# Will this change to a Trainium2 kernel pass its check?

The kernel runs 3 model parts in a row (internvit, dcn, santa) on the 8 cores of one Trainium2 chip. It is written with Tile and Bass and kept as a source tree under src/, which a build step joins into one file. The check builds it, runs it in the instruction-level simulator with the race detector on, and compares the outputs with a reference. The source before the change passes.

## The change

~~~diff
--- a/src/common/exchange.py
+++ b/src/common/exchange.py
@@ -3,36 +3,45 @@
 from concourse import mybir
 from concourse.replica_groups import get_cc_xor_peer_info, get_hbm_peer
 from src.common.types import CORES, GROUPS
+class Group:
+    def __init__(self, sem):
+        self.sem, self.broadcasts, self.single, self.sources = sem, 0, Counter(), []
 class Line:
     def __init__(self, tc, cc):
-        self.tc, self.cc, self.used, self.sent, self.sources = tc, cc, 0, None, []
-        self.broadcasts, self.single = 0, Counter()
+        self.tc, self.cc, self.used = tc, cc, 0
+        self.keep_count()
     def _sem(self):
         self.used += 1
         return self.cc.sems[self.used - 1]
     def keep_count(self):
-        self.sent = self._sem()
+        before, self.sent = getattr(self, "sent", None), Group(self._sem())
+        return before
+    def settle(self, group=None):
+        g = group or self.sent
+        if g.single:
+            for arm in self.tc.SwitchCoreId([mybir.EngineType.Pool], n=128):
+                self.cc.wait_inc(g.sem, g.broadcasts + g.single[arm.logical], acquire_for_writing=g.sources, block_collective=True)
+        else:
+            self.cc.wait_inc(g.sem, g.broadcasts, acquire_for_writing=g.sources, block_collective=True)
+        g.broadcasts, g.single, g.sources = 0, Counter(), []
     def _broadcast(self, out, mine, **pattern):
-        sem = self._sem()
-        if self.sent:
-            self.broadcasts += self.tc.nc.gpsimd.remote_dma_broadcast_local_sem_inc
-            self.sources.append(mine)
-        return sem, self.cc.remote_dma_broadcast_einops(out, mine, remote_sem=sem, local_sem=self.sent, **pattern)
+        sem, g = self._sem(), self.sent
+        g.broadcasts += self.tc.nc.gpsimd.remote_dma_broadcast_local_sem_inc
+        g.sources.append(mine)
+        return sem, self.cc.remote_dma_broadcast_einops(out, mine, remote_sem=sem, local_sem=g.sem, **pattern)
     def _single(self, arm, to, out, mine, sem):
-        if self.sent:
-            self.single[arm] += bin(to["dma_engine_mask"]).count("1")
-        self.cc.remote_dma(out, mine, remote_sem=sem, local_sem=self.sent, **to)
-    def gather(self, out, mine, pattern, **wait):
+        g = self.sent
+        g.single[arm] += bin(to["dma_engine_mask"]).count("1")
+        self.cc.remote_dma(out, mine, remote_sem=sem, local_sem=g.sem, **to)
+    def gather(self, out, mine, pattern):
         sem, inc = self._broadcast(out[:], mine[:], repeat=pattern)
-        self.cc.wait_inc(sem, inc, acquire=[out[:]], **wait)
-    def meet(self, flags, flag):
-        self.gather(flags, flag, "R p c -> S p R c", block_collective=True)
+        self.cc.wait_inc(sem, inc, acquire=[out[:]])
     def swap(self, out, mine, pattern):
         sem, inc = self._broadcast(out[:], mine[:], rearrange=pattern)
         self.cc.wait_inc(sem, inc, acquire=[out[:]])
     def to_sibling(self, out, mine):
         sem = self._sem()
-        self.sources += [mine] if self.sent else []
+        self.sent.sources.append(mine)
         for arm in self.tc.SwitchCoreId([mybir.EngineType.Pool], n=128):
             peer = get_hbm_peer(arm.pa)
             to = dict(pid=peer.peer_pid, routing_id=peer.peer_routing_id, dma_engine_mask=peer.peer_dma_mask)
@@ -40,7 +49,7 @@
         self.cc.wait_inc(sem, 16, acquire=[out])
     def to_first(self, *items):
         sem = self._sem()
-        self.sources += [mine for _, mine, _ in items] if self.sent else []
+        self.sent.sources += [mine for _, mine, _ in items]
         route = lambda core, rank, node: get_cc_xor_peer_info(core, rank, node_id_4=node)
         total = sum(bin(route(r, r, 0).peer_dma_mask).count("1") for r in range(1, CORES))
         for arm in self.tc.SwitchCoreId([mybir.EngineType.Pool], n=128):
@@ -52,9 +61,6 @@
                     self._single(arm.logical, to, slot(rank), mine, sem)
             else:
                 self.cc.wait_inc(sem, total * len(items), acquire=[every[:] for _, _, every in items])
-    def finish(self):
-        for arm in self.tc.SwitchCoreId([mybir.EngineType.Pool], n=128):
-            self.cc.wait_inc(self.sent, self.broadcasts + self.single[arm.logical], acquire_for_writing=self.sources, block_collective=True)
 class Exchange:
     def __init__(self, k):
         self.k = k
--- a/src/dcn/cross1.py
+++ b/src/dcn/cross1.py
@@ -63,7 +63,7 @@
         for step in (a.turn, a.statistics, a.keep):
             step()
         out, _ = share(k, f, d.parts[1], pp[1:3])
-        done = down(k, f, m, pp[3], None, range(11, 13))
+        done = down(k, f, m, pp[3], None, range(11, 14))
         out, shared = share(k, f, d.parts[2], pp[1:3], *out)
         f.finish(done, m.hid, pp[3], k.stream.slot("down2"), k.stream.slot("down3"))
         for o in out[2:]:
@@ -76,11 +76,12 @@
     b = Second(k, d, d.parts[1], pp[0][:, 0, :], pp[0][:, 1, :], pp[3][:, 0, :])
     c = Second(k, d, d.parts[2], pp[1][:, 0, :], pp[1][:, 1, :], pp[3][:, 1, :])
     with k.flows.section("dcn_others") as f:
-        k.stream.issue(f, "sd3", share_b(k, f, m, pp[3]))
+        share_b(k, f, m, pp[3])
         turned = turn_own(k, f, m.y0A, m.y0rA, s.every0["A"], pp[1][:, 1, :])
         b.within(f).product()
         b.total()
         b.hidden()
+        k.stream.issue(f, "sd3", b.summed)
         c.within(f).product()
         for mark in (b.z, b.summed):
             f.finish(mark, pp[0])
--- a/src/dcn/finish.py
+++ b/src/dcn/finish.py
@@ -36,7 +36,7 @@
         bank = [pp[0][:, i, 0:P].bitcast(BF16).rearrange("p (m q) -> p m q", m=2) for i in range(2)]
         ready = normalize(k, f, d, p)
         made = [deep(k, f, d, p, b, pp[1][:, b, :], ready) for b in range(2)]
-        done = down(k, f, m, pp[3], None, range(13, 16))
+        done = down(k, f, m, pp[3], None, range(14, 16))
         f.finish(done, m.hid, pp[3], k.stream.slot("down3"))
         for b, (m, z) in enumerate(made):
             f.pe.wait(m)
--- a/src/dcn/plan.py
+++ b/src/dcn/plan.py
@@ -8,13 +8,11 @@
     **parts("x1", lambda n, b: [2, 8 * n], F32, 57344, 63488, 62464),
     **parts("x1h", lambda n, b: [2, 8 * n], BF16, 65536, 66304, 67072),
     **parts("h1", lambda n, b: [2, 8 * n], BF16, 67584, 68352, 44544),
-    "flag": ([1], F32, 69120),
     "gn": ([256], BF16, 69632),
     "bn": ([256], BF16, 70144),
     "bd3": ([256], BF16, 70656),
     "pk2": ([128], BF16, 72192),
     "cols2": ([47], F32, 72448),
-    "flags": ([8, 1], F32, 76256),
     **parts("stall", lambda n, b: [8, b, 6], F32, 76512, 76896, 73152),
     "st3": ([2, 6], F32, 77280),
     **parts("st", lambda n, b: [b, 6], F32, 77376, 77440, 77344),
@@ -22,11 +20,13 @@
     **parts("rs", lambda n, b: [b], F32, 77568, 77600, 77792),
     "bc0": ([2], F32, 77728),
     **parts("h2all", lambda n, b: [8, 8 * n], BF16, 79872, 82944, 86016),
+    "d2gotA": ([8, 192], BF16, 82944),
 }
+OVER_WO = parts("x1all", lambda n, b: [8, 2, 8 * n], BF16, 0, 6144, 12288)
 OVER_UP = {
-    **parts("x1all", lambda n, b: [8, 2, 8 * n], BF16, 0, 6144, 12288),
-    **parts("d2got", lambda n, b: [8, 8 * n], BF16, 16384, 19456, 22528),
-    **parts("d2p", lambda n, b: [8, 8 * n], BF16, 24576, 27648, 30720),
+    "d2gotB": ([8, 192], BF16, 0),
+    "d2gotC": ([8, 128], BF16, 3072),
+    **parts("d2p", lambda n, b: [8, 8 * n], BF16, 5120, 8192, 11264),
 }
 OVER_C0 = {
     **parts("x2", lambda n, b: [2, 8 * n], F32, 0, 1536, 3072),
@@ -37,6 +37,6 @@
     **parts("y1", lambda n, b: [b, 256], BF16, 40960, 41984, 43008),
     **parts("h2", lambda n, b: [8 * n], BF16, 43520, 43904, 44288),
     "xpC": ([1, 256], F32, 63488),
-    "y1T": ([2, 192], BF16, 49152),
+    "y1T": ([2, 192], BF16, 71168),
 }
 
--- a/src/internvit/attend.py
+++ b/src/internvit/attend.py
@@ -81,7 +81,7 @@
         for to, part in pieces:
             ins = nc.vector.tensor_mul(to, part(mix), part(rc))
         self.mixfree[s % 2] = f.dve.tick(ins)
-    def stage(self, f, s, ahead, before=None, between=None):
+    def stage(self, f, s, ahead, before=None, between=None, late=0):
         if before is not None:
             self.invert(f, s - 1, 0)
         for kb in range(cfg.KB):
@@ -91,7 +91,7 @@
                 self.invert(f, s - 1, 1)
             if ahead and kb in UNITS_AT:
                 self.max_unit(f, s + 1, UNITS_AT.index(kb))
-            if before is not None and kb == 0:
+            if before is not None and kb == late:
                 self.divide(f, s - 1, before)
             for work in (between or {}).get(kb, ()):
                 work()
--- a/src/internvit/half_b.py
+++ b/src/internvit/half_b.py
@@ -21,14 +21,15 @@
         banks = [pair[:, 0, 0:256].rearrange("p (k q) -> p k q", k=4) for pair in (pp[0], pp[3])]
         f.dve.wait(xb)
         half = lambda i: [lambda: a.project(banks[i], range(4 * i, 4 * i + 4)), lambda: a.residual(range(4 * i, 4 * i + 4))]
-        att.stage(f, 3, False, v.mixb, {2: half(0), 4: half(1), 7: [a.mean]})
-        a.center()
+        att.stage(f, 3, False, v.mixb, {0: half(0), 2: half(1), 5: [a.mean, a.center], 7: [a.variance]}, 1)
         att.invert(f, 3, 0)
-        a.variance(lambda: att.invert(f, 3, 1))
+        att.invert(f, 3, 1)
+        a.finish()
         att.divide(f, 3, v.mixb)
-        k.stream.issue(f, "su3", f.pe.tick(warm(k, pp[3][:, 0, :], 96)))
-        a.finish()
         a.carry()
+        k.stream.issue(f, "su3", att.mixfree[1])
+        warm(k, pp[3][:, 0, :], 48)
+        f.pe.tick(warm(k, pp[3][:, 0, :], 1))
         f.finish(att.mixfree[1], v.mixb, v.rc, pp[1])
         f.finish(att.exps[att.blocks - 1], pp[2])
         f.finish(a.projected, k.stream.slot("wo0"), k.stream.slot("wo1"))
--- a/src/internvit/mlp.py
+++ b/src/internvit/mlp.py
@@ -48,9 +48,6 @@
         f.finish(done, m.hid, pp[3], k.stream.slot("down0"), k.stream.slot("down1"))
         f.finish(up.done[3], m.hB, *(k.stream.slot(f"up{j}") for j in range(4)))
         f.finish(up.out[3], m.hid, k.late.cols, pp[0], pp[1])
-def used_up(k, flag):
-    with k.flows.section("vit_used_up") as f:
-        f.finish(f.pool.tick(k.nc.gpsimd.memset(flag[:], 1.0)), flag)
 def share_a(k, f, m, pair, done, carried):
     nc = k.nc
     out = pair[:].rearrange("p b (m q) -> p (b m) q", m=4)
@@ -78,7 +75,6 @@
         act.append(f.act.tick(ins))
     f.finish(dve[1], m.cB, pair, k.late.cols)
     f.finish(act[1], m.sB, pair, k.late.cols)
-    return dve[0]
 def total_a(k, m):
     with k.flows.section("vit_total_A") as f:
         for p, q in PARTS.items():
--- a/src/internvit/plan.py
+++ b/src/internvit/plan.py
@@ -55,9 +55,9 @@
     "y0AB": ([8, 24], BF16, 59776),
     "y0AC": ([8, 16], BF16, 60160),
     "y0A": ([8, 64], BF16, 60416),
-    "y0rA": ([512], BF16, 59392),
+    "y0rA": ([512], BF16, 61440),
     "y0B": ([8, 64], BF16, 60416),
-    "y0rB": ([512], BF16, 61440),
+    "y0rB": ([512], BF16, 59392),
     "hB": ([2, 8, 64], BF16, 67584),
     "ob": ([8], F32, 77664),
     "db": ([8], F32, 77696),
--- a/src/santa/plan.py
+++ b/src/santa/plan.py
@@ -9,22 +9,23 @@
     "bd": ([256], BF16, 72640),
 }
 OVER_Y = {"every0A": ([8, 512], BF16, 0)}
-OVER_UP = {
+OVER_X1 = {
     "yall": ([8, 2, 192], BF16, 0),
     "every1B": ([8, 2, 256], BF16, 6144),
-    "st3all": ([8, 2, 6], F32, 16384),
-    "mv": ([2, 2], F32, 16768),
-    "rs": ([2], F32, 16800),
-    "every1C": ([8, 1, 256], BF16, 16896),
-    "tt": ([4, 192], F32, 24576),
-    "hid": ([8, 192], BF16, 27648),
-    "res": ([2, 192], BF16, 30720),
+}
+OVER_UP = {
+    "every1C": ([8, 1, 256], BF16, 0),
+    "hid": ([8, 192], BF16, 8192),
+    "res": ([2, 192], BF16, 13760),
+    "st3all": ([8, 2, 6], F32, 13312),
+    "mv": ([2, 2], F32, 13696),
+    "rs": ([2], F32, 13728),
 }
 OVER_SLOTS = {
     6: {"got0": ([8, 192], BF16, 0), "got1": ([8, 192], BF16, 3072)},
     7: {"every0B": ([8, 512], BF16, 0)},
     8: {"h": ([16, 192], BF16, 0)},
     11: {"every1A": ([8, 2, 256], BF16, 0)},
-    12: {f"every2{h}{i}": ([8, 128], BF16, 2048 * (2 * "ab".index(h) + i)) for h in "ab" for i in range(2)},
+    12: {"tt": ([4, 192], F32, 0)} | {f"every2{h}{i}": ([8, 128], BF16, 2048 * (2 * "ab".index(h) + i)) for h in "ab" for i in range(2)},
 }
 
--- a/src/schedule.py
+++ b/src/schedule.py
@@ -17,24 +17,24 @@
     ln1.padding(k, v)
     with k.x.line(SEMS, [t[:] for t in tiles]) as line:
         internvit(k, line, v, m, d, s, att)
-        tokens(k, line, m, d, s, dcn(k, line, m, d, s))
+        tokens(k, line, m, d, s, *dcn(k, line, m, d, s))
 def internvit(k, line, v, m, d, s, att):
     ln1.statistics(k, v, lambda f, *ready: qkv.prepare(k, f, v, *ready))
     line.gather(v.srall[0 : ln1.ROWS], v.sr[0 : ln1.ROWS], "R p c -> S p R c")
     enter.run(k, v, att)
     enter.to_owners(line, v.mixa, v.gotA)
+    line.settle()
     half_b.run(k, v, m, att)
+    line.to_sibling(m.hA[:, 1], m.hA[:, 0])
     enter.to_owners(line, v.mixb, v.gotB)
-    line.to_sibling(m.hA[:, 1], m.hA[:, 0])
     vmlp.first(k, v, m, lambda f: weights.fold(k, f), lambda f: small_loads(k, f, d, s))
     line.to_sibling(m.hB[:, 1], m.hB[:, 0])
+    line.settle()
     line.to_sibling(m.gA[:], m.sA[:])
     vmlp.second_up(k, m)
     vmlp.total_a(k, m)
     for p in d.parts:
         line.gather(p.yT, getattr(m, "y0A" + p.name), "R p j q -> S p R j q")
-    vmlp.used_up(k, d.flag)
-    line.meet(d.flags, d.flag)
 def dcn(k, line, m, d, s):
     a, b, c = d.parts
     x1 = lambda p: line.gather(p.x1all, p.x1h, "R p m c -> S p R m c")
@@ -48,12 +48,12 @@
     finish.run_a(k, d, m, s)
     line.gather(s.st3all[0 : a.rows], d.st3[0 : a.rows], "R p b c -> S p R b c")
     line.gather(s.yall, d.y1T, "R p m t -> S p R m t")
+    tokens_sent = line.keep_count()
     d2(c)
-    line.keep_count()
     others = cross1.others(k, d, m, s)
     line.to_sibling(m.gB[:], m.sB[:])
     h2(b)
-    return others
+    return others, tokens_sent
 def small_loads(k, f, d, s):
     b_down = k.ins[santa.N + "b_down"]
     weights.load_columns(k, f, d)
@@ -65,10 +65,11 @@
 def own_rows(s, m, half):
     every = s.every0[half]
     return lambda r: every[:, r], getattr(m, "y0r" + half)[:], every
-def tokens(k, line, m, d, s, others):
+def tokens(k, line, m, d, s, others, sent):
     a, b, c = d.parts
     smlp.run_up(k, s, *others)
     line.gather(c.h2all, c.h2, "R p c -> S p R c")
+    line.settle(sent)
     for p in (b, c):
         line.gather(p.stall[0 : p.rows], p.st[0 : p.rows], "R p b c -> S p R b c")
     line.to_first(rows(s, a), own_rows(s, m, "A"))
@@ -90,5 +91,5 @@
         y2 = ((s.every2a[i], P, s.y2a[i]), (s.every2b[i], 64, s.y2b[i]))
         line.to_first(*((lambda r, e=every, n=n: e[0:n, r], y[0:n], every) for every, n, y in y2))
         store(k, s, f"2.{i}")
-    line.finish()
+    line.settle()
 
--- a/src/setup.py
+++ b/src/setup.py
@@ -8,7 +8,7 @@
 from src.internvit import plan as vplan
 from src.santa import config as santa
 from src.santa import plan as splan
-SLOTS = [*range(19), 0, 1, 9]
+SLOTS = [*range(19), 2, 3, 9]
 def setup(k):
     sem, ins = k.tc.alloc_semaphore, k.ins
     some = lambda name, n: [sem(f"{name}{i}") for i in range(n)]
@@ -17,8 +17,8 @@
     k.stream.plan(vit.loads(ins) + dcn.loads(ins) + santa.loads(ins), SLOTS)
     place, over = k.arena.place, k.arena.over_slots
     v, m, d, s = place("vit", vplan.ENTER), place("mlp", vplan.MLP), place("dcn", dplan.PLACES), place("santa", splan.PLACES)
-    more = [(d, place("dcn2", dplan.LATER)), (d, over("dcn3", dplan.OVER_UP, 2, 4)), (d, over("dcn4", dplan.OVER_C0, 10))]
-    more += [(s, place("santa2", splan.OVER_Y)), (s, over("santa3", splan.OVER_UP, 2, 4))]
+    more = [(d, place("dcn2", dplan.LATER)), (d, over("dcn3", dplan.OVER_UP, 4, 2)), (d, over("dcn4", dplan.OVER_C0, 10)), (d, over("dcn5", dplan.OVER_WO, 0, 2))]
+    more += [(s, place("santa2", splan.OVER_Y)), (s, over("santa3", splan.OVER_UP, 4, 2)), (s, over("santa4", splan.OVER_X1, 0, 2))]
     more += [(s, over(f"santa_{n}", places, n)) for n, places in splan.OVER_SLOTS.items()]
     for layer, tensors in more:
         vars(layer).update(vars(tensors))
@@ -32,5 +32,5 @@
     return v, m, d, s
 def arrivals(v, m, d, s):
     parts = [getattr(p, n) for n in ("yT", "x1all", "d2got", "stall", "h2all") for p in d.parts]
-    return [v.srall, v.gotA, v.gotB, *(getattr(m, n + h) for n in "hg" for h in "AB"), d.flags, *parts, s.st3all, s.yall, *s.every0.values(), *s.every1.values(), s.got0, s.got1, *s.every2a, *s.every2b]
+    return [v.srall, v.gotA, v.gotB, *(getattr(m, n + h) for n in "hg" for h in "AB"), *parts, s.st3all, s.yall, *s.every0.values(), *s.every1.values(), s.got0, s.got1, *s.every2a, *s.every2b]
 
~~~

## Review

The diff moves the completion count of sends in src/common/exchange.py to Group and settle, drops the flag meeting, and changes src/schedule.py to settle at several places. This look at src/schedule.py asks in which order the sections and exchanges run, and which exchanges lie between the old meet and the arrivals in the reused weight slots.

~~~text
$ cat -n src/schedule.py | sed -n '14,93p'
14	    v, m, d, s = setup(k)
15	    pp, tiles = k.arena.pp, arrivals(v, m, d, s)
16	    att = Attend(k, v, (pp[0], pp[3]), [pp[2][:, i, :] for i in range(2)], [pp[1][:, i, :] for i in range(2)])
17	    ln1.padding(k, v)
18	    with k.x.line(SEMS, [t[:] for t in tiles]) as line:
19	        internvit(k, line, v, m, d, s, att)
20	        tokens(k, line, m, d, s, dcn(k, line, m, d, s))
21	def internvit(k, line, v, m, d, s, att):
22	    ln1.statistics(k, v, lambda f, *ready: qkv.prepare(k, f, v, *ready))
23	    line.gather(v.srall[0 : ln1.ROWS], v.sr[0 : ln1.ROWS], "R p c -> S p R c")
24	    enter.run(k, v, att)
25	    enter.to_owners(line, v.mixa, v.gotA)
26	    half_b.run(k, v, m, att)
27	    enter.to_owners(line, v.mixb, v.gotB)
28	    line.to_sibling(m.hA[:, 1], m.hA[:, 0])
29	    vmlp.first(k, v, m, lambda f: weights.fold(k, f), lambda f: small_loads(k, f, d, s))
30	    line.to_sibling(m.hB[:, 1], m.hB[:, 0])
31	    line.to_sibling(m.gA[:], m.sA[:])
32	    vmlp.second_up(k, m)
33	    vmlp.total_a(k, m)
34	    for p in d.parts:
35	        line.gather(p.yT, getattr(m, "y0A" + p.name), "R p j q -> S p R j q")
36	    vmlp.used_up(k, d.flag)
37	    line.meet(d.flags, d.flag)
38	def dcn(k, line, m, d, s):
39	    a, b, c = d.parts
40	    x1 = lambda p: line.gather(p.x1all, p.x1h, "R p m c -> S p R m c")
41	    d2 = lambda p: line.swap(p.d2got, p.d2p, "R p s c -> s p R c")
42	    st = lambda p: line.gather(p.stall[0 : p.rows], p.st[0 : p.rows], "R p b c -> S p R b c")
43	    h2 = lambda p: line.gather(p.h2all, p.h2, "R p c -> S p R c")
44	    cross0.run(k, d)
45	    x1(a), d2(a), x1(b)
46	    cross1.run_a(k, d, m)
47	    h2(a), st(a), x1(c), d2(b)
48	    finish.run_a(k, d, m, s)
49	    line.gather(s.st3all[0 : a.rows], d.st3[0 : a.rows], "R p b c -> S p R b c")
50	    line.gather(s.yall, d.y1T, "R p m t -> S p R m t")
51	    d2(c)
52	    line.keep_count()
53	    others = cross1.others(k, d, m, s)
54	    line.to_sibling(m.gB[:], m.sB[:])
55	    h2(b)
56	    return others
57	def small_loads(k, f, d, s):
58	    b_down = k.ins[santa.N + "b_down"]
59	    weights.load_columns(k, f, d)
60	    own = [(s.bd[:, P * i : P * i + P], b_down[bass.ds(k.spid * P + 1024 * i, P)]) for i in range(2)]
61	    f.finish(weights.load_rows(k, f, d, *own), s.bd)
62	def rows(s, p):
63	    every = s.every1[p.name]
64	    return lambda r: every[0 : p.rows, r], p.y1[0 : p.rows], every
65	def own_rows(s, m, half):
66	    every = s.every0[half]
67	    return lambda r: every[:, r], getattr(m, "y0r" + half)[:], every
68	def tokens(k, line, m, d, s, others):
69	    a, b, c = d.parts
70	    smlp.run_up(k, s, *others)
71	    line.gather(c.h2all, c.h2, "R p c -> S p R c")
72	    for p in (b, c):
73	        line.gather(p.stall[0 : p.rows], p.st[0 : p.rows], "R p b c -> S p R b c")
74	    line.to_first(rows(s, a), own_rows(s, m, "A"))
75	    vmlp.total_b(k, m)
76	    smlp.own_rows(k, s, m)
77	    line.to_first(own_rows(s, m, "B"))
78	    for what in ("1A", "0A", "0B"):
79	        store(k, s, what)
80	    smlp.run_down(k, s)
81	    line.swap(s.got0, s.part0, "R p s t -> s p R t")
82	    line.swap(s.got1, s.part1, "R p s t -> s p R t")
83	    finish.run_others(k, d, s)
84	    k.apid = k.nc.scalar.partition_id()
85	    for p in (c, b):
86	        line.to_first(rows(s, p))
87	        store(k, s, "1" + p.name)
88	    for i in range(2):
89	        reduce(k, s, i)
90	        y2 = ((s.every2a[i], P, s.y2a[i]), (s.every2b[i], 64, s.y2b[i]))
91	        line.to_first(*((lambda r, e=every, n=n: e[0:n, r], y[0:n], every) for every, n, y in y2))
92	        store(k, s, f"2.{i}")
93	    line.finish()
~~~

It showed the flag meeting at line 37 behind the y0A gathers, with x1, d2 and h2 exchanges following from line 45. The diff places dcn3 and santa3 by over_slots on slots 4 and 5, dcn5 and santa4 on slots 0 and 1. Where are over_slots, the slots and stream.issue defined, and which lines issue loads or finish slots?

~~~text
$ grep -rnE 'over_slots|SLOTS|stream\.(issue|slot|plan|need|wait)|def (issue|slot|plan|place|share_b|turn_own|loads)\b' src
src/internvit/config.py:12:def loads(ins):
src/internvit/mlp.py:18:                f.finish(o, v.gotB, k.stream.slot("wo0"), k.stream.slot("wo1"))
src/internvit/mlp.py:31:        f.finish(up.done[3], m.hA, *(k.stream.slot(f"up{j}") for j in range(4)))
src/internvit/mlp.py:39:        f.finish(done, m.hid, *(k.stream.slot(f"down{j}") for j in range(4)))
src/internvit/mlp.py:48:        f.finish(done, m.hid, pp[3], k.stream.slot("down0"), k.stream.slot("down1"))
src/internvit/mlp.py:49:        f.finish(up.done[3], m.hB, *(k.stream.slot(f"up{j}") for j in range(4)))
src/internvit/mlp.py:67:def share_b(k, f, m, pair):
src/internvit/mlp.py:88:        k.stream.issue(f, "sd1", ins)
src/internvit/half_b.py:29:        k.stream.issue(f, "su3", f.pe.tick(warm(k, pp[3][:, 0, :], 96)))
src/internvit/half_b.py:34:        f.finish(a.projected, k.stream.slot("wo0"), k.stream.slot("wo1"))
src/internvit/enter.py:10:        k.stream.issue(f, "d1")
src/internvit/enter.py:54:        k.stream.issue(f, "su0", att.mixfree[1])
src/dcn/config.py:4:def loads(ins):
src/dcn/rows.py:2:def turn_own(k, f, y, rows, every, bank, *free):
src/dcn/cross0.py:68:        f.finish(z0, k.stream.slot("c0"))
src/dcn/cross0.py:69:        f.finish(z1, k.stream.slot("d1"))
src/dcn/cross0.py:74:        f.finish(shared, k.stream.slot("d23"), k.c.ident)
src/dcn/finish.py:30:    f.finish(z, p.h2all, d.bn, d.bd3, k.c.ident, k.stream.slot("d23"))
src/dcn/finish.py:40:        f.finish(done, m.hid, pp[3], k.stream.slot("down3"))
src/dcn/finish.py:53:        f.finish(z, p.h2all, d.bn, d.bd3, k.stream.slot("d23"))
src/dcn/weights.py:9:        f.finish(m, k.stream.slot(key))
src/dcn/cross1.py:20:        f.finish(self.z, p.x1all, k.stream.slot("c1"))
src/dcn/cross1.py:68:        f.finish(done, m.hid, pp[3], k.stream.slot("down2"), k.stream.slot("down3"))
src/dcn/cross1.py:73:        f.finish(shared, k.stream.slot("d23"), k.c.ident)
src/dcn/cross1.py:79:        k.stream.issue(f, "sd3", share_b(k, f, m, pp[3]))
src/common/arena.py:4:SLOTS, SLOT_BYTES = 15, 8192
src/common/arena.py:6:LATE_SLOTS, LATE_AT = 4, 8192
src/common/arena.py:8:CONST_AT = RING_AT + SLOTS * SLOT_BYTES
src/common/arena.py:20:        self.ring = [self._at(f"ring{i}", [SLOT_BYTES // 2], BF16, RING_AT + i * SLOT_BYTES) for i in range(SLOTS)]
src/common/arena.py:21:        self.ring += [self._at(f"ring{SLOTS + i}", [SLOT_BYTES // 2], BF16, WORK_AT + LATE_AT + i * SLOT_BYTES) for i in range(LATE_SLOTS)]
src/common/arena.py:23:    def over_slots(self, layer, places, slot, n=1):
src/common/arena.py:27:    def place(self, layer, places, area=WORK_AT, limit=WORK_BYTES):
src/common/stream.py:7:    def plan(self, loads, slots):
src/common/stream.py:11:    def slot(self, key):
src/common/stream.py:19:    def issue(self, flow, upto, credit=None):
src/setup.py:11:SLOTS = [*range(19), 0, 1, 9]
src/setup.py:17:    k.stream.plan(vit.loads(ins) + dcn.loads(ins) + santa.loads(ins), SLOTS)
src/setup.py:18:    place, over = k.arena.place, k.arena.over_slots
src/setup.py:22:    more += [(s, over(f"santa_{n}", places, n)) for n, places in splan.OVER_SLOTS.items()]
src/santa/config.py:5:def loads(ins):
(44 lines in all)
~~~

It pointed to src/common/arena.py, src/common/stream.py and three loads functions; slot use in src/santa was not among the forty lines printed. The question is how over_slots turns a slot number into an address, and what stream.issue waits for.

~~~text
$ grep -rnE 'RING_AT|WORK_AT|_at\(|ring|slots|self\.(at|keys|order|next|loads|queue)|credit|f"(wo|up|down|su|sd|c|d)|"(wo|up|down|su|sd|c|d)[0-9]*"' src/common
src/common/params.py:5:        self.at, self.rows = {}, 0
src/common/params.py:7:            self.at[name] = self.rows
src/common/params.py:13:            mark = f.load(lane, sem, self.raw[self.at[name] : self.at[name] + src.shape[0], :], src)
src/common/params.py:24:        a = self.at[name] + i
src/common/params.py:27:        return self.cols[:, self.at[name] : self.at[name] + n]
src/common/params.py:29:        a = self.at[name] + i
src/common/arena.py:7:RING_AT = 0
src/common/arena.py:8:CONST_AT = RING_AT + SLOTS * SLOT_BYTES
src/common/arena.py:9:WORK_AT = CONST_AT + CONST_BYTES
src/common/arena.py:11:TOTAL = WORK_AT + WORK_BYTES
src/common/arena.py:20:        self.ring = [self._at(f"ring{i}", [SLOT_BYTES // 2], BF16, RING_AT + i * SLOT_BYTES) for i in range(SLOTS)]
src/common/arena.py:21:        self.ring += [self._at(f"ring{SLOTS + i}", [SLOT_BYTES // 2], BF16, WORK_AT + LATE_AT + i * SLOT_BYTES) for i in range(LATE_SLOTS)]
src/common/arena.py:23:    def over_slots(self, layer, places, slot, n=1):
src/common/arena.py:24:        return self.place(layer, places, RING_AT + slot * SLOT_BYTES, n * SLOT_BYTES)
src/common/arena.py:25:    def _at(self, name, free, dtype, offset):
src/common/arena.py:26:        return self.nc.alloc_sbuf_tensor_at(name, [P, *free], dtype, offset=self.base + offset)
src/common/arena.py:27:    def place(self, layer, places, area=WORK_AT, limit=WORK_BYTES):
src/common/arena.py:34:            setattr(out, name, self._at(f"{layer}_{name}", free, dtype, area + offset))
src/common/flow.py:18:        self.done, self.lanes, self.section, self.loads = done, lanes, section, {}
src/common/flow.py:23:        self.loads[sem] = self.loads.get(sem, 0) + 16
src/common/flow.py:24:        return (sem, self.loads[sem], self.section)
src/common/stream.py:4:        self.sems = [tc.alloc_semaphore(f"slot_{i}") for i in range(len(arena.ring))]
src/common/stream.py:5:        self.keys, self.loads, self.slots, self.marks = [], {}, {}, {}
src/common/stream.py:6:        self.next = 0
src/common/stream.py:7:    def plan(self, loads, slots):
src/common/stream.py:8:        for (key, parts), slot in zip(loads, slots, strict=True):
src/common/stream.py:9:            self.keys.append(key)
src/common/stream.py:10:            self.loads[key], self.slots[key] = parts, slot
src/common/stream.py:12:        return self.arena.ring[self.slots[key]]
src/common/stream.py:15:        for i, (_, (a, b)) in enumerate(self.loads[key]):
src/common/stream.py:19:    def issue(self, flow, upto, credit=None):
src/common/stream.py:20:        flow.sp.wait(credit)
src/common/stream.py:21:        last = self.keys.index(upto)
src/common/stream.py:22:        while self.next <= last:
src/common/stream.py:23:            key = self.keys[self.next]
src/common/stream.py:24:            for part, (src, _) in enumerate(self.loads[key]):
src/common/stream.py:25:                self.marks[key] = flow.load(flow.sp, self.sems[self.slots[key]], self.view(key, part), src)
src/common/stream.py:27:            self.next += 1
~~~

It showed fifteen ring slots of 8192-byte pitch from RING_AT, slots 15 to 18 laid over the work area, and issue waiting on its credit in the SP queue before loading keys in list order. Which keys does each loads function list, and in what order?

~~~text
$ grep -rnE '\[\(f?"|\(f?"[a-z]+[0-9]*(\{[a-z]+\})?", [\[(]|slot\(f?"s|loads\(|slot\((key|name)|\+= \[|SLOT_BYTES =|_BYTES, |s\.(hid|tt|res|every1|y2)\b' src
src/outputs.py:21:            rows(to.rearrange("p (r c) -> p r c", r=8), s.every1[what[1]][0 : to.shape[0], :, b, :])
src/internvit/config.py:12:def loads(ins):
src/internvit/config.py:14:    out = [(f"wo{j}", [(rows("w_o")[:, 4 * j : 4 * j + 4, :], (4, D))]) for j in range(2)]
src/internvit/config.py:15:    out += [(f"up{j}", [(rows("w_up")[:, 4 * (j % 2) : 4 * (j % 2) + 4, D * (j // 2) : D * (j // 2) + D], (4, D))]) for j in range(4)]
src/internvit/config.py:16:    out += [(f"down{j}", [(rows("w_down")[:, 4 * j : 4 * j + 4, :], (4, D))]) for j in range(4)]
src/internvit/ln1.py:9:def start_loads(k, f, v):
src/internvit/ln1.py:40:        xl, e, weights = start_loads(k, f, v)
src/schedule.py:29:    vmlp.first(k, v, m, lambda f: weights.fold(k, f), lambda f: small_loads(k, f, d, s))
src/schedule.py:57:def small_loads(k, f, d, s):
src/schedule.py:63:    every = s.every1[p.name]
src/dcn/config.py:4:def loads(ins):
src/dcn/config.py:7:    return out + [("d23", [(rows("w_d2"), (2, 1024)), (rows("w_d3"), (8, 256))])]
src/dcn/finish.py:54:        keep(k, f, p, s.every1["A"], m)
src/dcn/finish.py:59:        c = rows(k, f, d, d.parts[2], [pp[3][:, 0, :]], s.every1["C"])
src/dcn/finish.py:60:        b = rows(k, f, d, d.parts[1], [pp[2][:, i, :] for i in range(2)], s.every1["B"])
src/dcn/weights.py:9:        f.finish(m, k.stream.slot(key))
src/common/arena.py:4:SLOTS, SLOT_BYTES = 15, 8192
src/common/arena.py:17:        stack.enter_context(nc.sbuf_tensor("arena", [P, TOTAL + 32], mybir.dt.uint8))
src/common/arena.py:20:        self.ring = [self._at(f"ring{i}", [SLOT_BYTES // 2], BF16, RING_AT + i * SLOT_BYTES) for i in range(SLOTS)]
src/common/arena.py:21:        self.ring += [self._at(f"ring{SLOTS + i}", [SLOT_BYTES // 2], BF16, WORK_AT + LATE_AT + i * SLOT_BYTES) for i in range(LATE_SLOTS)]
src/common/arena.py:22:        self.pp = [nc.alloc_psum_tensor(f"pp{i}", [P, 2, 512], F32) for i in range(4)]
src/common/arena.py:24:        return self.place(layer, places, RING_AT + slot * SLOT_BYTES, n * SLOT_BYTES)
src/common/stream.py:17:                return self.slot(key)[:, at : at + a * b].rearrange("p (a b) -> p a b", a=a)
src/common/stream.py:26:            flow.finish(self.marks[key], self.slot(key))
src/common/exchange.py:35:        self.sources += [mine] if self.sent else []
src/common/exchange.py:43:        self.sources += [mine for _, mine, _ in items] if self.sent else []
src/setup.py:17:    k.stream.plan(vit.loads(ins) + dcn.loads(ins) + santa.loads(ins), SLOTS)
src/setup.py:21:    more += [(s, place("santa2", splan.OVER_Y)), (s, over("santa3", splan.OVER_UP, 2, 4))]
src/setup.py:22:    more += [(s, over(f"santa_{n}", places, n)) for n, places in splan.OVER_SLOTS.items()]
src/setup.py:28:    s.every0, s.every1 = ({p: getattr(s, n + p) for p in parts} for n, parts in (("every0", "AB"), ("every1", "ABC")))
src/setup.py:35:    return [v.srall, v.gotA, v.gotB, *(getattr(m, n + h) for n in "hg" for h in "AB"), d.flags, *parts, s.st3all, s.yall, *s.every0.values(), *s.every1.values(), s.got0, s.got1, *s.every2a, *s.every2b]
src/santa/down.py:10:        z = f.pe.tick(accumulate(k, bank, ((w[j // 2][:, j % 2, m * P : (m + 1) * P], s.hid[:, j, :]) for j in range(8))))
src/santa/down.py:25:            shares = [got[:, r, t] for r in range(8)] + [s.res[:, i, t]]
src/santa/down.py:35:        f.finish(z, got, s.res, k.c.ident)
src/santa/config.py:5:def loads(ins):
src/santa/config.py:7:    out = [(f"su{j}", [(rows("w_up")[:, 4 * j : 4 * j + 4, :], (4, 1024))]) for j in range(4)]
src/santa/config.py:8:    return out + [(f"sd{j}", [(rows("w_down")[:, 2 * j : 2 * j + 2, :], (2, 2048))]) for j in range(4)]
src/santa/mlp.py:28:            m = f.dve.tick(nc.vector.tensor_copy(s.res[:, i : i + 1, :], blocks[:, bass.ds(k.pid + 8 * i, 1), :]))
src/santa/mlp.py:29:        f.finish(m, s.res, s.yall)
src/santa/mlp.py:32:        f.finish(norm.h[15], s.tt, s.rs, k.c.eps5)
(47 lines in all)
~~~

It showed wo, up and down keys first, so sd1 and sd2 now reload slots 2 and 3, those of up0 and up1, and santa/mlp.py lines 29 and 32 finish res, yall and tt. The diff puts tt on slot 12, and hid and res on slot 5, that of up3, with hid over d2pB. When does run_up write them, and after which waits?

~~~text
$ cat -n src/santa/mlp.py | sed -n '1,62p'
1	import concourse.bass as bass
2	from src.dcn.rows import turn_own
3	from src.santa.down import down
4	from src.santa.up import Norm, spread, up
5	def run_up(k, s, b, c):
6	    pp, nc = k.arena.pp, k.nc
7	    with k.flows.section("santa_up") as f:
8	        def evacuate():
9	            b.within(f).evacuate()
10	            c.within(f).evacuate()
11	        def statistics():
12	            b.statistics()
13	            c.statistics()
14	        def keep():
15	            b.keep()
16	            c.keep()
17	        rows = spread(k, f, s, pp[2], evacuate)
18	        norm = Norm(k, f, s, rows, pp[2])
19	        c.total()
20	        c.hidden()
21	        b.turn()
22	        c.turn()
23	        f.pe.wait(c.summed)
24	        banks = [pp[i // 2][:, i % 2, :].rearrange("p (m q) -> p m q", m=2) for i in range(4)]
25	        hid = up(k, f, s, norm, banks, statistics, keep)
26	        blocks = s.yall[:].rearrange("p r m t -> p (r m) t")
27	        for i in range(2):
28	            m = f.dve.tick(nc.vector.tensor_copy(s.res[:, i : i + 1, :], blocks[:, bass.ds(k.pid + 8 * i, 1), :]))
29	        f.finish(m, s.res, s.yall)
30	        f.finish(c.kept, pp[3])
31	        f.finish(norm.last, pp[2], s.mv, s.st3all)
32	        f.finish(norm.h[15], s.tt, s.rs, k.c.eps5)
33	        f.finish(hid[-1], pp[0], pp[1], s.hid, k.tail.cols)
34	        f.end(s.h, k.c.identf, k.c.ident, *(k.stream.slot(f"su{j}") for j in range(4)), lanes=("pe",))
35	def own_rows(k, s, vm):
36	    with k.flows.section("vit_rows") as f:
37	        f.finish(turn_own(k, f, vm.y0B, vm.y0rB, s.every0["B"], k.arena.pp[2][:, 0, :]), k.arena.pp[2])
38	def run_down(k, s):
39	    pp = k.arena.pp
40	    with k.flows.section("santa_down") as f:
41	        banks = [pp[2 + i // 2][:, i % 2, :] for i in range(4)]
42	        z, last = down(k, f, s, banks)
43	        for m in last:
44	            f.finish(m, pp[2], pp[3])
45	        f.finish(z, s.hid, *(k.stream.slot(f"sd{j}") for j in range(4)))
~~~

It showed run_up reading yall at line 28, filling res by a DVE copy, and finishing tt with norm.h[15] and hid with hid[-1]. Spread, Norm and up come from src/santa/up.py. Where in src/santa/up.py are tt, hid and mv written, and which waits stand before those writes?

~~~text
$ cat -n src/santa/up.py | sed -n '1,78p'
1	from src.santa import config as cfg
2	from src.common.norm import aggregate, inverse_root
3	from src.common.types import ACT, ALU, GELU, P
4	def spread(k, f, s, bank, beside):
5	    nc, c = k.nc, k.c
6	    m = aggregate(k, f, [s.mv[0:96, b, :] for b in range(2)], [s.st3all[0:96, :, b, :] for b in range(2)])
7	    r = inverse_root(k, f, s.rs[0:96], s.mv[0:96, :, 1], c.eps5[0:96], m)
8	    nc.scalar.preload_act_table_set(GELU)
9	    beside()
10	    f.pe.wait(m, r)
11	    for i in range(2):
12	        for b in range(2):
13	            col = s.mv[0:96, b, 0:1] if i == 0 else s.rs[0:96, b : b + 1]
14	            ins = nc.tensor.matmul(bank[:, i, 96 * b : 96 * b + 96], col.broadcast_to([96, P]), c.identf[0:96, 0:96], start=b == 0, stop=b == 1, skip_group_check=True)
15	    return f.pe.tick(ins)
16	class Norm:
17	    def __init__(self, k, f, s, spread, rows):
18	        self.k, self.f, self.s, self.spread, self.rows, self.h = k, f, s, spread, rows, {}
19	    def block(self, j):
20	        k, f, s, nc = self.k, self.f, self.s, self.k.nc
21	        t = s.tt[:, j % 4, :]
22	        f.dve.wait(self.spread, self.h.get(j - 4))
23	        m = f.dve.tick(nc.vector.tensor_tensor(t, s.yall[:, j // 2, j % 2, :], self.rows[:, 0, 0:192], ALU.subtract))
24	        f.dve.wait(m)
25	        m = self.last = f.dve.tick(nc.vector.tensor_tensor(t, t, self.rows[:, 1, 0:192], ALU.mult))
26	        f.act.wait(m)
27	        self.h[j] = f.act.tick(nc.scalar.activation(s.h[:, j, :], t, ACT.Identity, bias=k.tail.col(cfg.N + "b_m", j), scale=k.tail.col(cfg.N + "g_m", j)))
28	def up(k, f, s, norm, banks, between, behind):
29	    nc = k.nc
30	    w = [k.stream.view(f"su{j}") for j in range(4)]
31	    def mul(m, j):
32	        return nc.tensor.matmul(banks[m // 2][:, m % 2, 0:192], w[j // 4][:, j % 4, m * P : (m + 1) * P], s.h[:, j, :], start=j == 0 and m % 2 == 0, stop=j == 15, skip_group_check=True)
33	    for j in range(12):
34	        norm.block(j)
35	        if j == 3:
36	            between()
37	        f.pe.wait(norm.h[j])
38	        for m in range(8):
39	            mul(m, j)
40	    for j in range(12, 16):
41	        norm.block(j)
42	    behind()
43	    out = []
44	    for bank in range(4):
45	        for m in (2 * bank, 2 * bank + 1):
46	            for j in range(12, 16):
47	                f.pe.wait(norm.h[j])
48	                ins = mul(m, j)
49	        f.act.wait(f.pe.tick(ins))
50	        for m in (2 * bank, 2 * bank + 1):
51	            out.append(f.act.tick(nc.scalar.activation(s.hid[:, m, :], banks[bank][:, m % 2, 0:192], ACT.Gelu_apprx_tanh, bias=k.tail.col(cfg.N + "b_up", m))))
52	    return out
~~~

It showed hid written by ACT at line 51 after its wait for PE at line 49, and tt written by DVE from line 23. hid at slot 4 offset 8192 lies on d2pB of the diff, a counted source that settle(sent) acquires only after run_up. How does the library treat a source sent with local_sem until wait_inc acquires it for writing?

~~~text
$ grep -rnE 'acquire_for_writing|block_collective|def (wait_inc|remote_dma|remote_dma_broadcast_einops|_?release|collective)\b|local_sem\b' lib/concourse
(library or docs, not printed)
~~~

The grep pointed to lib/concourse/bass_interp.py line 1549, on what ends an access that no semaphore on its core announces, and to open_sends.py and quad_alltoall.py line 747. This look at bass_interp.py asks whether a receipt by the peer, followed by st3all from that peer, also orders the source read of d2pB before a later local write, or whether nothing but the wait on the count does.

~~~text
$ cat -n lib/concourse/bass_interp.py | sed -n '1522,1600p'
(library or docs, not printed)
~~~

Lines 1548 to 1550 of bass_interp.py say that an access which no semaphore on that core announces ends with the sender's local count, once this is full for its group; they did not show whether a peer's answer also orders the read of a source. The question carried on is what docs/ says of rewriting the source of a send, with and without local_sem and acquire_for_writing.

~~~text
$ grep -rnE 'acquire_for_writing|local_sem|(rewrit|overwrit|reus)[a-z]* (of )?(the|its|a|that) (sourc|send|sent|buffer)|sender.s (read|source)|source of (a|the) send' docs
(library or docs, not printed)
~~~

Line 319 of 02-tile.md in docs/ says that neither a manual dependency of class Sync nor tc.strict_bb_all_engine_barrier() waits until a send that counts local_sem has ended, and refers to a Tile collective class; it did not settle answers from peers. Which lines of lib/ say what retires the read of a send's source in the race detector and in that class?

~~~text
$ grep -rnE 'class TileCollectiveC|[rR]etire.*(read|send|sourc|count)|(read|send|sourc)[a-z]* .*retire|send'"'"'s (read|source)|reads? of (its|the|a send'"'"'s) source|source of (a|the|each) send|peer'"'"'s (receipt|answer|reply)|full count' lib/concourse
(library or docs, not printed)
~~~

The grep pointed to tile.py line 603 for the class and to bass_interp_rust.pyi line 605 for the group count; it did not yet say whether answers count. This look at bass_interp_rust.pyi asks which event alone ends the read of a source that counts local_sem.

~~~text
$ cat -n lib/concourse/bass_interp_rust.pyi | sed -n '556,635p'
(library or docs, not printed)
~~~

It showed at lines 601 to 605 that an access for which no semaphore is named on its core (the case given is a source without a read_sem that lies on the same chip as the sender) can end in two ways: with the arrivals of the transfer, or with the sender's local count when it is full for the group. So arrivals may also order d2pB. This look at tile.py from line 603 asks whether the build itself refuses or blocks a write over a source before acquire_for_writing, or spoils hid at the late settle.

~~~text
$ cat -n lib/concourse/tile.py | sed -n '603,682p'
(library or docs, not printed)
~~~

tile.py lines 632 to 641 answered half: Tile does not track the completion of a send that counts local_sem, so a dependency on it carries just the send's own waits and, for a dependent on Pool's queue, its issue. Those lines did not say whether settle(sent) spoils hid. What remains is whether d2pB is read out before run_up fills hid, and what the race detector reports.

## Verdict

1. The diff gives every send local_sem. Before, sends ahead of keep_count at schedule.py line 52 had none, and Tile tracked their completion (tile.py 632-641). Now Tile does not follow the completion of any of them.
2. Weighing most: d2pB, [8, 192] BF16, is 8*192*2 = 3072 bytes at slot 4 + 8192. The diff places hid at the same base, offset and shape. d2(b) sends d2pB at line 47; ACT writes hid at up.py line 51 inside run_up. settle(sent), which acquires that source, stands after run_up and the c.h2all gather: too late.
3. Arrivals may also end the read of a source on the sender's chip that names no read_sem (bass_interp_rust.pyi 601-605); here that likely takes a return from each peer that received d2gotB. On a semaphore of the block's own (not a kept one), the marker of an arrival wait without block_collective=True executes nothing itself (tile.py 605-607), so st3all and yall, from finish.run_a for part A, likely do not depend on d2gotB. h2(b) would answer it, but likely is first read in finish.run_others, after run_up. The hid write is therefore likely unordered with the read.
4. tt leaves d2pA for slot 12; res and st3all avoid d2pC (11264 + 2048 = 13312). These overlaps are closed by offsets.
5. Still open, weighed lower: slot 2 and 3 reloads, y1T's neighbours, the removed flag meeting, down3 against sd3, and the attention order; their lines were not all read.
6. Outcome: the race detector likely reports ACT's hid write against the d2pB send.

Forecast: data race.

## The check

~~~text
tile_stack_internvit_dcn_santa.py: 37 modules, 1685 lines
E   concourse.bass_interp.WorkerRaceCondition: Worker process crashed during simulation: 1 (exit code 1), 2 (exit code 1), 3 (exit code 1), 4 (exit code 1), 5 (exit code 1), 6 (exit code 1), 7 (exit code 1), 8 (exit code 1)
E   Worker 1 raised bass_rust.RaceCondition: Single-core race (core 0)
E   WRITE(timed_kernel/santa3_hid_281) without proper synchronization with prior op READ(timed_kernel/dcn3_d2pB_269) that updates collective_0_88 to 256, but this WRITE only waited on collective_0_88 >= 80. The prior op reads the source of core 0's remote-DMA group 16: 8 of 8 directions arrived; core 0 semaphore 159: arrival value 2, this WRITE is ordered after 16; core 2 semaphore 159: arrival value 16, this WRITE is ordered after 0; core 7 semaphore 159: arrival value 16, this WRITE is ordered after 0; core 5 semaphore 159: arrival value 16, this WRITE is ordered after 0; core 6 semaphore 159: arrival value 16, this WRITE is ordered after 0; core 3 semaphore 159: arrival value 16, this WRITE is ordered after 0; core 1 semaphore 159: arrival value 16, this WRITE is ordered after 0; core 4 semaphore 159: arrival value 16, this WRITE is ordered after 0 (semaphore values counted in increments since the start of the program).
E   Prior Instruction I-2830 :  PL RemoteDMABroadcastHostgenTriggerAnt wait:S[act0]>=42 out=[dt.bfloat16@timed_kernel/dcn3_d2gotB_266_set:[[1536, 128], [1, 1536]]] in=[dt.bfloat16@timed_kernel/dcn3_d2pB_269_set:[[1536, 128], [1, 1536]]] contiguous_bytes=384 remote_sem=159 remote_sem_name=collective_16_88 local_sem_update=SyncUpdate(sync_type='semaphore', id=143, ant_name='collective_0_88', update_mode='sem-add-imm', update_value=16, update_reg=None) src_stride_d=384 src_stride_i=262144 src_stride_j=0 dst_stride_s=384 dst_stride_i=262144 dst_stride_j=0 dim_i=128 dim_j=1 dst_shared=False cce=0 cce_dtype=0 replica_group_size=8 port_peer_only=False  layer=timed_kernel
E   Current Instruction I-3424 : ACT Activation wait:S[act2]>=20 out=[dt.bfloat16@timed_kernel/santa3_hid_281_set:[[1536, 128], [1, 192]]] in=[dt.float32@pp0_set:[[1024, 128], [1, 192]], dt.float32@timed_kernel/dcn_cols2_232_set+39:[[47, 128], [1, 1]], 1, 0] func=ActivationFunctionType.Gelu_apprx_tanh  update:S[act0]++1 layer=timed_kernel
E   Prior READ AP: PhysicalAccessPattern(ap=[[1536, 128], [1, 192]], offset=0, dtype=dt.bfloat16, dynamic_ap_info=None, memref='timed_kernel/dcn3_d2pB_269', memsetref='timed_kernel/dcn3_d2pB_269_set', shape_register=None, bass_ap=None)
E   Current WRITE AP: PhysicalAccessPattern(ap=[[1536, 128], [1, 192]], offset=0, dtype=dt.bfloat16, dynamic_ap_info=None, memref='timed_kernel/santa3_hid_281', memsetref='timed_kernel/santa3_hid_281_set', shape_register=None, bass_ap=None)
E   Shadow view of prior READ:1348
E   Shadow view of current WRITE:1348
E   Prior Instruction Traceback:
E     File "test_sim_stack_internvit_dcn_santa.py", line 1161, in test_tile_stack_internvit_dcn_santa
E       _rtest()
E     File "test_sim_stack_internvit_dcn_santa.py", line 867, in test_tile_stack_internvit_dcn_santa
E       _ret = tile_stack_internvit_dcn_santa_kernel(tc, ins, outs)
E     File "src/main.py:23, in tile_stack_internvit_dcn_santa_kernel
E       schedule__run(k)
E     File "src/schedule.py:20, in schedule__run
E       schedule__tokens(k, line, m, d, s, *schedule__dcn(k, line, m, d, s))
E     File "src/schedule.py:47, in schedule__dcn
E       h2(a), st(a), x1(c), d2(b)
E     File "src/schedule.py:41, in <lambda>
E       d2 = lambda p: line.swap(p.d2got, p.d2p, "R p s c -> s p R c")
E     File "src/common/exchange.py:40, in swap
E       sem, inc = self._broadcast(out[:], mine[:], rearrange=pattern)
E     File "src/common/exchange.py:31, in _broadcast
E       return sem, self.cc.remote_dma_broadcast_einops(out, mine, remote_sem=sem, local_sem=g.sem, **pattern)
E     File "concourse/tile.py", line 989, in remote_dma_broadcast_einops
E     File "concourse/bass.py", line 830, in remote_dma_broadcast_einops
E   Current Instruction Traceback:
E     File "test_sim_stack_internvit_dcn_santa.py", line 1161, in test_tile_stack_internvit_dcn_santa
E       _rtest()
E     File "test_sim_stack_internvit_dcn_santa.py", line 867, in test_tile_stack_internvit_dcn_santa
E       _ret = tile_stack_internvit_dcn_santa_kernel(tc, ins, outs)
E     File "src/main.py:23, in tile_stack_internvit_dcn_santa_kernel
E       schedule__run(k)
E     File "src/schedule.py:20, in schedule__run
E       schedule__tokens(k, line, m, d, s, *schedule__dcn(k, line, m, d, s))
E     File "src/schedule.py:70, in schedule__tokens
...
E     File "src/santa/up.py:51, in santa_up__up
E       out.append(f.act.tick(nc.scalar.activation(s.hid[:, m, :], banks[bank][:, m % 2, 0:192], common_types__ACT.Gelu_apprx_tanh, bias=k.tail.col(santa_config__N + "b_up", m))))
E   caused by RuntimeError: in instruction I-3424: OpDebugInfo(OpDebugInfoData { op_name: None, tensorizer_id: None, filename: Some("tile_stack_internvit_dcn_santa.py"), lineno: Some(1519), bass_funcname: Some("santa_up__up"), kernel_name: Some("test_tile_stack_internvit_dcn_santa:timed_kernel"), 
E   (The other workers' errors are in this exception's `raised`, and on stderr.)
1 failed
~~~

## Finding the cause

The message names ACT's write of santa3_hid against the d2pB send, and the write is ordered after 0 of the arrivals on cores 1 to 7. One possible cure is another place for hid, and d2pA, at offset 5120 and as large, is a candidate. Does src/dcn/cross1.py make h2A from d2gotA, so that every h2A arrival answers the d2pA send?

~~~text
$ cat -n src/dcn/cross1.py | sed -n '1,80p'
1	from src.dcn import config as cfg
2	from src.dcn.cross0 import product, share
3	from src.dcn.rows import turn_own
4	from src.internvit.feed import down
5	from src.internvit.mlp import share_b
6	from src.common.norm import statistics
7	from src.common.pe import accumulate, turn
8	from src.common.types import ACT, ALU, LOG_EXP, P
9	class Second:
10	    def __init__(self, k, d, p, product_bank, sum_bank, rows_bank):
11	        self.k, self.d, self.p = k, d, p
12	        self.z1, self.z2, self.turned = p.two(product_bank), sum_bank[:, 0 : p.n], rows_bank[0 : p.rows, 0 : 256 * p.blocks]
13	    def within(self, f):
14	        self.f = f
15	        return self
16	    def product(self, *free):
17	        k, f, p = self.k, self.f, self.p
18	        f.pe.wait(*free)
19	        self.z = product(k, f, self.z1, k.stream.view("c1"), lambda j: p.x1all[:, j // 2, j % 2, :], 16)
20	        f.finish(self.z, p.x1all, k.stream.slot("c1"))
21	    def evacuate(self):
22	        k, f, p, nc = self.k, self.f, self.p, self.k.nc
23	        f.dve.wait(self.z)
24	        for m in range(2):
25	            t = f.dve.tick(nc.vector.scalar_tensor_tensor(p.x2[:, m, :], self.z1[:, m, :], k.tail.col(cfg.N + "b_c1", m), p.own[:, m, :], ALU.add, ALU.mult))
26	        f.dve.wait(t)
27	        self.read = t
28	        self.crossed = f.dve.tick(nc.vector.tensor_add(p.x2[:], p.x2[:], p.x1[:]))
29	        f.finish(self.crossed, p.x1, p.own, p.x2, self.d.cols2)
30	    def total(self, *free):
31	        k, f, p = self.k, self.f, self.p
32	        f.pe.wait(*free)
33	        self.shares = f.pe.tick(accumulate(k, self.z2, ((k.c.ident[:], p.d2got[:, r, :]) for r in range(8))))
34	        f.finish(self.shares, p.d2got)
35	    def hidden(self):
36	        k, f, p = self.k, self.f, self.p
37	        f.act.wait(self.shares)
38	        self.summed = f.act.tick(k.nc.scalar.activation(p.h2[:], self.z2, ACT.Relu, bias=k.tail.col(cfg.N + "b_d2", 0)))
39	        f.finish(self.summed, p.h2, self.d.cols2)
40	    def turn(self, *free):
41	        k, f, p = self.k, self.f, self.p
42	        f.pe.wait(self.crossed, *free)
43	        out = [self.turned[:, 256 * b + P * m : 256 * b + P * m + P] for b in range(p.blocks) for m in range(2)]
44	        self.rows = f.pe.tick(turn(k, out, [p.x2[:, m, p.block(b)] for b in range(p.blocks) for m in range(2)], exact=True))
45	        f.finish(self.rows, p.x2, k.c.identf)
46	    def statistics(self):
47	        k, f, p = self.k, self.f, self.p
48	        self.taken = statistics(k, f, p.st[0 : p.rows], self.turned, p.blocks, self.rows)
49	        f.finish(self.taken, p.st)
50	    def keep(self):
51	        k, f, p = self.k, self.f, self.p
52	        f.act.wait(self.rows, self.taken)
53	        self.kept = f.act.tick(k.nc.scalar.copy(p.xp[0 : p.rows].rearrange("p b c -> p (b c)"), self.turned))
54	        f.finish(self.kept, p.xp)
55	def run_a(k, d, m):
56	    pp = k.arena.pp
57	    with k.flows.section("dcn_second_a") as f:
58	        k.nc.scalar.preload_act_table_set(LOG_EXP)
59	        a = Second(k, d, d.parts[0], pp[0][:, 0, :], pp[0][:, 1, :], pp[0][:, 0, :]).within(f)
60	        for step in (a.product, a.evacuate, a.total, a.hidden):
61	            step()
62	        down(k, f, m, pp[3], None, range(8, 11))
63	        for step in (a.turn, a.statistics, a.keep):
64	            step()
65	        out, _ = share(k, f, d.parts[1], pp[1:3])
66	        done = down(k, f, m, pp[3], None, range(11, 14))
67	        out, shared = share(k, f, d.parts[2], pp[1:3], *out)
68	        f.finish(done, m.hid, pp[3], k.stream.slot("down2"), k.stream.slot("down3"))
69	        for o in out[2:]:
70	            f.finish(o, pp[1], pp[2])
71	        for mark in (a.summed, a.kept):
72	            f.finish(mark, pp[0])
73	        f.finish(shared, k.stream.slot("d23"), k.c.ident)
74	def others(k, d, m, s):
75	    pp = k.arena.pp
76	    b = Second(k, d, d.parts[1], pp[0][:, 0, :], pp[0][:, 1, :], pp[3][:, 0, :])
77	    c = Second(k, d, d.parts[2], pp[1][:, 0, :], pp[1][:, 1, :], pp[3][:, 1, :])
78	    with k.flows.section("dcn_others") as f:
79	        share_b(k, f, m, pp[3])
80	        turned = turn_own(k, f, m.y0A, m.y0rA, s.every0["A"], pp[1][:, 1, :])
~~~

Lines 33 to 39 answered yes: h2A comes from a sum over d2gotA, so each core's h2A arrival answers d2pA, while d2gotB is first read in others. The run asks whether hid on d2pA's bytes, 5120 to 8192, is accepted in the kernel that otherwise keeps the change.

The detector names ACT's write of santa3_hid (src/santa/up.py line 51) against the read of d2pB by the send of src/schedule.py line 47. With the local_sem that the diff gives this send in src/common/exchange.py, Tile no longer tracks its completion, and settle(sent) comes after run_up. Arrivals could order it, but the write is ordered after 0 on cores 1 to 7: peers first read d2gotB in others, and their st3all and yall data do not come from it. hid lies exactly on d2pB, now at 8192 from slot 4 and before the change at 27648 from slot 2; what is new is the local_sem on the send. On d2pA, 5120 + 8*192*2 = 8192, peers turn d2gotA into h2A (src/dcn/cross1.py lines 33 to 38), and likely finish.run_a reads h2allA before run_up.

~~~diff
--- a/src/santa/plan.py
+++ b/src/santa/plan.py
@@ -15,7 +15,7 @@
 }
 OVER_UP = {
     "every1C": ([8, 1, 256], BF16, 0),
-    "hid": ([8, 192], BF16, 8192),
+    "hid": ([8, 192], BF16, 5120),
     "res": ([2, 192], BF16, 13760),
     "st3all": ([8, 2, 6], F32, 13312),
     "mv": ([2, 2], F32, 13696),
~~~

The check likely passes: the h2A arrivals from all cores order the d2pA read before ACT writes hid, and hid at 5120 to 8192 stays clear of every1C below 4096, d2pB from 8192, and st3all and res above 13312. The count waits and the settle positions stay as they are.

~~~text
tile_stack_internvit_dcn_santa.py: 37 modules, 1685 lines
Relative error of output 0 in the simulator: 2.665e-03
Relative error of output 1 in the simulator: 4.486e-03
Relative error of output 2 in the simulator: 5.110e-03
1 passed
~~~

## Why

With the change, src/common/exchange.py gives the d2pB send a local_sem; by lib/concourse/tile.py, Tile then does not follow that send's completion. hid shared d2pB's bytes before the change too. run_up writes hid ahead of settle(sent), and the detector raised RaceCondition: ACT's write had waited for collective_0_88 >= 80, the send takes it to 256, and on cores 1 to 7 the write was ordered after 0 of semaphore 159. With hid alone moved to 5120, on d2pA, the check passed. cross1.py makes h2A from d2gotA, so h2A arrivals likely order that read; no run isolates this, nor the local_sem alone.

In these versions, hid on d2pB passed while its send named no local_sem and failed once it named one with settle(sent) after the write; hid on d2pA passed with that late settle.

Read before the verdict: src/schedule.py:14-93, src/santa/mlp.py:1-62, src/santa/up.py:1-78, lib/concourse/bass_interp.py:1522-1600, lib/concourse/bass_interp_rust.pyi:556-635, lib/concourse/tile.py:603-682.
